# Will this change to a Trainium2 kernel pass its check?

The kernel runs 3 model parts in a row (tinystar, lstm, stablelm) on the 8 cores of one Trainium2 chip. It is written with Tile and Bass and kept as a source tree under src/, which a build step joins into one file. The check builds it, runs it in the instruction-level simulator with the race detector on, and compares the outputs with a reference. The source before the change passes.

## The change

~~~diff
--- a/src/common/norm.py
+++ b/src/common/norm.py
@@ -22,7 +22,7 @@
     nc = k.nc
     for i in range(n):
         s = source(i)
-        if i % 3 == 2:
+        if i % 2:
             nc.scalar.activation(out=out[:, i, :], in_=ps[:, s * P : (s + 1) * P], func=ACT.Identity, scale=gain[:, i : i + 1], bias=bias[:, i : i + 1])
             continue
         k.mark = nc.vector.tensor_scalar(out=out[:, i, :], in0=ps[:, s * P : (s + 1) * P], scalar1=gain[:, i : i + 1], scalar2=bias[:, i : i + 1], op0=ALU.mult, op1=ALU.add)
--- a/src/lstm/plan.py
+++ b/src/lstm/plan.py
@@ -2,7 +2,7 @@
 from src.common.arena import Span
 from src.common.kit import BF16, CORES, F32
 from src.tinystar.config import RUN
-from src.lstm.config import GATES, K, NEXT_ROWS, P, PARTS, ROWS, SEQS, SOURCE_K, STEPS, WIDTH
+from src.lstm.config import GATES, K, NEXT_ROWS, P, ROWS, SEQS, SOURCE_K, STEPS, WIDTH
 LOAD, HAND, LAST = "t1.attend", "hand", "l7"
 def spans():
     out = [
@@ -18,11 +18,10 @@
         Span("l_xT2", [P, CORES, 2, SOURCE_K, RUN], BF16, HAND, LAST),
         Span("l_x_own", [P, ROWS], BF16, HAND, LAST),
         Span("l_next", [NEXT_ROWS, P], BF16, "l1", "l2"),
-        Span("l_y1", [SEQS, STEPS, P], BF16, HAND, LAST),
+        Span("l_y1", [SEQS, STEPS, P], BF16, HAND, "end"),
     ]
     used = ["l0", "l2"] + [f"l{min(s, STEPS - 1)}" for s in range(2, STEPS + 1)]
     out += [Span(f"l_state{s}", [P, K, SEQS], BF16, HAND, used[s]) for s in range(STEPS + 1)]
-    out += [Span("l_y1_all", [SEQS, CORES, (PARTS[1][1] - PARTS[1][0]) * P], BF16, "l7", "end")]
     out += [Span(f"l_mine{s}", [P, SEQS], BF16, HAND, LAST) for s in range(2)]
     out += [Span(f"l_cell{s}", [P, SEQS], F32, HAND, LAST) for s in range(2)]
     out += [Span(f"l_act{s}", [P, 8, SEQS], F32, HAND, LAST) for s in range(2)]
--- a/src/lstm/project.py
+++ b/src/lstm/project.py
@@ -11,16 +11,16 @@
     at, count = s * SEQS, min(SEQS, NEXT_ROWS - s * SEQS)
     if count > 0:
         nc.vector.tensor_copy(a.tile("l_next")[at : at + count, :], ps[0:count, :])
-def buffer(k):
-    return k.nc.dram_tensor("y1_first", [CORES, SEQS, (PARTS[0][1] - PARTS[0][0]) * P], BF16)[:, :, :]
+def buffer(k, part):
+    first, last = PARTS[part]
+    return k.nc.dram_tensor(f"y1_all{part}", [CORES, SEQS, (last - first) * P], BF16)[:, :, :]
 def send(k, part):
     first, last = PARTS[part]
     y1 = k.arena.tile("l_y1")[:, first:last, :].rearrange("p s n -> p (s n)")
     return k.exchange.to_first(f"y1{part}", y1)
 def store(k, part, every):
     first, last = PARTS[part]
-    order = "c p" if part == 0 else "p c"
-    view = k.outs[1].rearrange(f"(s p) (c n) -> {order} s n", p=SEQS, n=P)
+    view = k.outs[1].rearrange("(s p) (c n) -> c p s n", p=SEQS, n=P)
     def rows():
         for s in range(first, last):
             k.nc.sync.dma_start(out=view[:, :, s, :], in_=every[:, :, (s - first) * P : (s - first + 1) * P])
--- a/src/schedule.py
+++ b/src/schedule.py
@@ -6,11 +6,11 @@
 from src.lstm import load as l_load, plan as l_plan, project as l_project, start as l_start, step as l_step
 from src.lstm.config import PAIR, PARTS, STEPS
 from src.stablelm import inputs as s_inputs, load as s_load, plan as s_plan, project as s_project, qkv as s_qkv, rope, score, soft, value
-from src.stablelm.config import CHUNKS, HELD, K as K_BLOCKS, LOADS, SCORES, TURNS, VALUES
+from src.stablelm.config import CHUNKS, HELD, K as K_BLOCKS, LOADS, SCORES, TURNS
 from src.tinystar import attend, ffn, finish, load as t_load, plan as t_plan, project as t_project, qkv as t_qkv
 from src.tinystar.config import LAYERS, P, RUN
 STAGES = ["setup"] + [f"t{i}.{s}" for i in range(LAYERS) for s in ("norm", "qkv", "attend", "proj", "ffn")]
-STAGES += ["hand"] + [f"l{s}" for s in range(STEPS)] + ["svalue", "sproj", "end"]
+STAGES += ["hand"] + [f"l{s}" for s in range(STEPS)] + ["end"]
 def all_spans():
     return consts.spans("setup", "end") + warm.spans("setup", "l7") + stream.spans("setup", "t1.ffn") + t_plan.spans() + l_plan.spans() + s_plan.spans()
 WARM_NORM, WARM_EXCHANGE = 12, 12
@@ -54,38 +54,32 @@
 def lstm(k, y0, y0T, between):
     slots = {n: flat(k.arena.tile(f"l_xT{n[1]}"), 2) for n in ("x1", "x2")}
     slots |= {f"state{s}": k.arena.tile(f"l_state{s}")[:] for s in range(1, STEPS + 1)}
-    slots |= {"x3": k.arena.tile("s_x")[:], "y0": finish.buffer(k), "y10": l_project.buffer(k)}
+    slots |= {"x3": k.arena.tile("s_x")[:], "mixT": flat(k.arena.tile("s_mixT_all"), 2)}
+    slots |= {"y0": finish.buffer(k), "y2": s_project.buffer(k)} | {f"y1{n}": l_project.buffer(k, n) for n in range(len(PARTS))}
     with k.exchange.session(slots), by_hand(k, "PE", "DVE", "ACT", "POOL"):
         l_start.inputs(k, y0T)
         twice = l_start.state(k)
         l_start.own_block(k)
-        k.stream.hold(slots["x2"])
-        states = [k.arena.tile("l_state0")[:]]
+        states, banks = [k.arena.tile("l_state0")[:]], l_step.input_parts(k, 0)
         for s in range(STEPS):
-            if s % PAIR == 0:
-                banks = l_step.input_parts(k, s)
-            if s != HELD:
-                between.loads(s, None)
             if s == 2:
                 l_project.step_rows(k, 1, states[2])
                 s_inputs.gather(k)
             l_step.state_part(k, s, banks, states[s])
             mine, twice = l_step.cell(k, s, banks, twice)
             states.append(l_step.spread(k, s, mine))
-            if s == 3:
-                between.y0 = k.exchange.to_first("y0", y0[:])
+            between.sends(s, y0)
+            between.loads(s, slots["x3"] if s == HELD else None)
             if s not in (0, 2):
                 l_project.step_rows(k, s - 1, states[s])
-            if s == HELD:
-                between.loads(s, slots["x3"])
-            between.step(s)
+            between.first(s)
+            if s % PAIR == 1 and s + 1 < STEPS:
+                banks = l_step.input_parts(k, s + 1)
+            between.then(s)
             if s < 2:
                 warm.products(k, WARM_EXCHANGE, 7)
-            if s == 5:
-                finish.store(k, between.y0)
-            if s == PARTS[0][1]:
-                between.y1 = l_project.send(k, 0)
         l_project.step_rows(k, STEPS - 1, states[STEPS])
+        between.last()
 class Between:
     def __init__(self, k):
         self.k, self.raw = k, {}
@@ -104,36 +98,52 @@
     def turns(self, s):
         for chunk in TURNS.get(s, ()):
             self.turn(chunk)
-    def step(self, s):
+    def sends(self, s, y0):
+        if s == 3:
+            self.y0 = self.k.exchange.to_first("y0", y0[:])
+        if s == 5:
+            finish.store(self.k, self.y0)
+        if s == STEPS - 1:
+            self.y1 = l_project.send(self.k, 0)
+    def first(self, s):
         k = self.k
         if s == 2:
             self.hT = s_qkv.normed(k)
         if s == 3:
-            ps = s_qkv.start(k)
-            s_qkv.products(k, ps, self.hT, range(K_BLOCKS))
-            self.qkv = s_qkv.rows(k, ps)
+            self.ps = s_qkv.start(k)
+            s_qkv.products(k, self.ps, self.hT, range(K_BLOCKS))
+        if s == 5:
+            self.scores(s)
+            self.p = soft.softmax(k, score.stored(k, self.ps))
+    def then(self, s):
+        k = self.k
+        if s == 3:
+            self.qkv = s_qkv.rows(k, self.ps)
             rope.turn(k, self.qkv)
-            self.qd = score.columns(k, self.qkv)
+            self.qd, self.ps = score.columns(k, self.qkv), score.start(k)
             score.new_key(k, self.qkv)
-        if s == 4:
-            self.ps = score.start(k)
-        if s in SCORES:
-            for c in range(*SCORES[s]):
-                score.past(k, self.ps, self.qd, c)
+        self.turns(s)
+        if s in (3, 4):
+            self.scores(s)
         if s == 5:
-            self.p = soft.softmax(k, score.stored(k, self.ps))
             self.new_ps = value.new_part(k, self.qkv)
-            self.pd = value.columns(k, self.p)
+            self.pd, self.ps = value.columns(k, self.p), value.start(k)
         if s == 6:
-            self.ps = value.start(k)
-        if s in VALUES:
-            for c in range(*VALUES[s]):
+            for c in range(CHUNKS):
                 value.past(k, self.ps, self.pd, c)
-        self.turns(s)
-def stablelm(k, begun):
-    for c in range(VALUES[STEPS - 1][1], CHUNKS):
-        value.past(k, begun.ps, begun.pd, c)
-    return value.mix(k, begun.ps, begun.new_ps)
+            self.mixT = value.mix(k, self.ps, self.new_ps)
+            s_load.out_weight(k)
+        if s == 7:
+            s_project.output(k, self.mixT)
+    def scores(self, s):
+        for c in range(*SCORES[s]):
+            score.past(self.k, self.ps, self.qd, c)
+    def last(self):
+        k = self.k
+        y1 = l_project.send(k, 1)
+        s_project.store(k)
+        l_project.store(k, 0, self.y1)
+        l_project.store(k, 1, y1)
 def run(tc, ctx, kit):
     k = kit
     k.arena = Arena(tc, ctx, all_spans(), STAGES)
@@ -145,12 +155,4 @@
     s_load.vectors(k)
     score.clear(k)
     lstm(k, y0, y0T, begun)
-    last = {"y11": k.arena.tile("l_y1_all")[:], "y2": k.arena.tile("s_y2_all")[:], "mixT": flat(k.arena.tile("s_mixT_all"), 2)}
-    with k.exchange.session(last):
-        s_load.out_weight(k)
-        l_project.store(k, 0, begun.y1)
-        mixT = stablelm(k, begun)
-        y1 = l_project.send(k, 1)
-        l_project.store(k, 1, y1)
-        s_project.output(k, mixT)
 
--- a/src/stablelm/config.py
+++ b/src/stablelm/config.py
@@ -13,9 +13,8 @@
 CHUNKS = SEQS // CHUNK
 RAWS = 3
 TURN = 4
-LOADS = {2: (0, 1, 2), 3: (3, 4, 5, 6, 7, 8), 4: (9, 10, 11, 12), 5: (13,), 6: (14, 15)}
+LOADS = {2: (0, 1, 2), 3: (3, 4, 5, 6, 7, 8), 4: (9, 10, 11), 5: (12, 13), 6: (14, 15)}
 TURNS = {2: (0, 1), 3: (2, 3, 4), 4: (5, 6, 7)}
 HELD = 2
-SCORES = {4: (0, 4), 5: (4, 8)}
-VALUES = {6: (0, 4), 7: (4, 7)}
+SCORES = {3: (0, 2), 4: (2, 5), 5: (5, 8)}
 
--- a/src/stablelm/plan.py
+++ b/src/stablelm/plan.py
@@ -4,15 +4,14 @@
 from src.stablelm.config import CHUNK, CHUNKS, HALF, HEAD, HI, K, LO, LOADS, OWN, OWN_WIDTH, P, PAST, RAWS, ROT, SCORES, SEQS, TURNS
 PARAM_ROWS = 2 * K
 def spans():
-    z = "end"
     out = norm.spans("s", HALF, "l2", "l2") + params.spans("s", PARAM_ROWS, "hand", "hand", "l2")
     out += [
         Span("s_w_qkv", [P, K, 3 * OWN_WIDTH], BF16, "t0.attend", "l3"),
-        Span("s_w_o", [P, K, OWN_WIDTH], BF16, "l7", z),
+        Span("s_w_o", [P, K, OWN_WIDTH], BF16, "l6", "l7"),
         Span("s_b_qkv", [1, 3 * OWN_WIDTH], BF16, "hand", "l3"),
         Span("s_turn", [P, 2 * ROT], BF16, "hand", "l3"),
-        Span("s_x", [P, CORES, P], BF16, "hand", z),
-        Span("s_x_own", [P, OWN_WIDTH], BF16, "l2", z),
+        Span("s_x", [P, CORES, P], BF16, "hand", "l2"),
+        Span("s_x_own", [P, OWN_WIDTH], BF16, "l2", "l7"),
         Span("s_hT", [P, K, P], BF16, "l2", "l3"),
         Span("s_qkv", [P, 3 * OWN_WIDTH], F32, "l3", "l5"),
         Span("s_rot", [P, 4, 2 * OWN, ROT], F32, "l3", "l3"),
@@ -23,19 +22,18 @@
         Span("s_sT", [P, SEQS * OWN], F32, "l5", "l5"),
         Span("s_p", [P, LO, OWN, HI], BF16, "l5", "l5"),
         Span("s_e", [P, OWN, LO, HI], F32, "l5", "l5"),
-        Span("s_pd", [P, SEQS, LO, OWN], BF16, "hand", "svalue"),
+        Span("s_pd", [P, SEQS, LO, OWN], BF16, "hand", "l6"),
         Span("s_pv", [P, OWN_WIDTH], BF16, "l5", "l5"),
-        Span("s_mixT", [P, 2, P], BF16, "svalue", "svalue"),
-        Span("s_mix_half", [P, 2, P], F32, "svalue", "svalue"),
-        Span("s_odd", [HEAD, SEQS, OWN], F32, "svalue", "svalue"),
-        Span("s_mixT_all", [P, CORES, 2, P], BF16, "l7", z),
-        Span("s_y2", [P, OWN_WIDTH], BF16, "sproj", z),
-        Span("s_y2_all", [P, CORES, OWN_WIDTH], BF16, "l7", z),
+        Span("s_mixT", [P, 2, P], BF16, "l6", "l6"),
+        Span("s_mix_half", [P, 2, P], F32, "l6", "l6"),
+        Span("s_odd", [HEAD, SEQS, OWN], F32, "l6", "l6"),
+        Span("s_mixT_all", [P, CORES, 2, P], BF16, "hand", "l7"),
+        Span("s_y2", [P, OWN_WIDTH], BF16, "l7", "end"),
     ]
     turned = {c: f"l{s}" for s, chunks in TURNS.items() for c in chunks}
     come = {c: f"l{s}" for s, chunks in LOADS.items() for c in chunks}
     out += [Span(f"s_k{i}", [P, CHUNK, LO * HEAD], BF16, turned[i], "l4" if i < SCORES[4][1] else "l5") for i in range(CHUNKS)]
     out += [Span(f"s_raw{i}", [P, CHUNK, LO * HEAD], BF16, come[i], "l4") for i in range(RAWS)]
-    out += [Span(f"s_v{i}", [P, CHUNK, LO * HEAD], BF16, come[CHUNKS + i], "svalue") for i in range(CHUNKS)]
+    out += [Span(f"s_v{i}", [P, CHUNK, LO * HEAD], BF16, come[CHUNKS + i], "l6") for i in range(CHUNKS)]
     return out
 
--- a/src/stablelm/project.py
+++ b/src/stablelm/project.py
@@ -1,5 +1,7 @@
-from src.common.kit import ALU
-from src.stablelm.config import K, OWN_WIDTH, P
+from src.common.kit import ALU, BF16, CORES
+from src.stablelm.config import K, OWN_WIDTH, P, SEQS
+def buffer(k):
+    return k.nc.dram_tensor("y2_all", [CORES, SEQS, OWN_WIDTH], BF16)[:, :, :]
 def output(k, mixT):
     nc, a = k.nc, k.arena
     ps, w = a.bank(4, [P, OWN_WIDTH]), a.tile("s_w_o")
@@ -7,6 +9,8 @@
         nc.tensor.matmul(ps[:], lhsT=mixT[:, i // 2, i % 2, :], rhs=w[:, i, :], start=i == 0, stop=i == K - 1)
     mine = a.tile("s_y2")
     nc.vector.tensor_tensor(out=mine[:], in0=ps[:], in1=a.tile("s_x_own")[:], op=ALU.add)
-    every = k.exchange.to_first("y2", mine[:])
-    k.exchange.on_first(lambda: nc.sync.dma_start(out=k.outs[2], in_=every.rearrange("p c f -> p (c f)")))
+    k.y2 = k.exchange.to_first("y2", mine[:])
+def store(k):
+    view = k.outs[2].rearrange("b (c n) -> c b n", c=CORES)
+    k.exchange.on_first(lambda: k.nc.sync.dma_start(out=view, in_=k.y2))
 
~~~

## Review

The change moves the stablelm tail into the LSTM session and re-lifetimes many spans. Which stages, calls and orders does the unchanged src/schedule.py hold around lstm?

~~~text
$ cat -n src/schedule.py | sed -n '1,80p'
1	from src.common import consts, stream, warm
2	from src.common.arena import Arena
3	from src.common.exchange import Exchange
4	from src.common.order import by_hand
5	from src.common.stream import Stream
6	from src.lstm import load as l_load, plan as l_plan, project as l_project, start as l_start, step as l_step
7	from src.lstm.config import PAIR, PARTS, STEPS
8	from src.stablelm import inputs as s_inputs, load as s_load, plan as s_plan, project as s_project, qkv as s_qkv, rope, score, soft, value
9	from src.stablelm.config import CHUNKS, HELD, K as K_BLOCKS, LOADS, SCORES, TURNS, VALUES
10	from src.tinystar import attend, ffn, finish, load as t_load, plan as t_plan, project as t_project, qkv as t_qkv
11	from src.tinystar.config import LAYERS, P, RUN
12	STAGES = ["setup"] + [f"t{i}.{s}" for i in range(LAYERS) for s in ("norm", "qkv", "attend", "proj", "ffn")]
13	STAGES += ["hand"] + [f"l{s}" for s in range(STEPS)] + ["svalue", "sproj", "end"]
14	def all_spans():
15	    return consts.spans("setup", "end") + warm.spans("setup", "l7") + stream.spans("setup", "t1.ffn") + t_plan.spans() + l_plan.spans() + s_plan.spans()
16	WARM_NORM, WARM_EXCHANGE = 12, 12
17	def flat(tile, lead):
18	    names = " ".join("abc"[: len(tile.shape) - lead])
19	    return tile[:].rearrange(f"p r {names} -> p r ({names})") if len(tile.shape) > 3 else tile[:]
20	def tinystar(k):
21	    x_in = t_load.tokens(k)
22	    t_load.norms(k)
23	    t_load.weights(k, 0, "kv")
24	    k.stream.hold(x_in[P - RUN :])
25	    t_load.weights(k, 0, "q")
26	    t_load.vectors(k)
27	    with k.exchange.session({f"kv{i}": k.arena.tile(f"t_kv_all{i}")[:] for i in range(LAYERS)}):
28	        for layer in range(LAYERS):
29	            hT = t_qkv.normed(k, layer, 0, 7, x_in if layer == 0 else None)
30	            every = t_qkv.keys_values(k, layer, hT)
31	            if layer == 0:
32	                t_load.mask(k)
33	                t_load.blanks(k)
34	            k.stream.hold(every)
35	            for part in ("o", "up", "down"):
36	                t_load.weights(k, layer, part)
37	            if layer == 0:
38	                s_load.weights(k)
39	                for part in ("kv", "q"):
40	                    t_load.weights(k, 1, part)
41	            else:
42	                l_load.weights(k)
43	            qz, out = t_qkv.queries(k, layer, hT)
44	            warm.products(k, WARM_EXCHANGE, 6, out)
45	            keys, values = t_qkv.spread(k, every)
46	            mixT = attend.attend(k, qz, keys, values)
47	            out = t_project.attention_out(k, layer, mixT)
48	            warm.products(k, WARM_NORM, 4, out)
49	            hT = t_qkv.normed(k, layer, 1, 5)
50	            out = ffn.ffn(k, layer, hT)
51	            if layer + 1 < LAYERS:
52	                warm.products(k, WARM_NORM, 4, out)
53	    return finish.rounded(k)
54	def lstm(k, y0, y0T, between):
55	    slots = {n: flat(k.arena.tile(f"l_xT{n[1]}"), 2) for n in ("x1", "x2")}
56	    slots |= {f"state{s}": k.arena.tile(f"l_state{s}")[:] for s in range(1, STEPS + 1)}
57	    slots |= {"x3": k.arena.tile("s_x")[:], "y0": finish.buffer(k), "y10": l_project.buffer(k)}
58	    with k.exchange.session(slots), by_hand(k, "PE", "DVE", "ACT", "POOL"):
59	        l_start.inputs(k, y0T)
60	        twice = l_start.state(k)
61	        l_start.own_block(k)
62	        k.stream.hold(slots["x2"])
63	        states = [k.arena.tile("l_state0")[:]]
64	        for s in range(STEPS):
65	            if s % PAIR == 0:
66	                banks = l_step.input_parts(k, s)
67	            if s != HELD:
68	                between.loads(s, None)
69	            if s == 2:
70	                l_project.step_rows(k, 1, states[2])
71	                s_inputs.gather(k)
72	            l_step.state_part(k, s, banks, states[s])
73	            mine, twice = l_step.cell(k, s, banks, twice)
74	            states.append(l_step.spread(k, s, mine))
75	            if s == 3:
76	                between.y0 = k.exchange.to_first("y0", y0[:])
77	            if s not in (0, 2):
78	                l_project.step_rows(k, s - 1, states[s])
79	            if s == HELD:
80	                between.loads(s, slots["x3"])
~~~

Those lines showed STAGES, the slots of the LSTM session and the loop up to the HELD loads at line 80. What do the rest of the loop, Between and run do, and where do the stream holds and session ends stand?

~~~text
$ cat -n src/schedule.py | sed -n '80,157p'
80	                between.loads(s, slots["x3"])
81	            between.step(s)
82	            if s < 2:
83	                warm.products(k, WARM_EXCHANGE, 7)
84	            if s == 5:
85	                finish.store(k, between.y0)
86	            if s == PARTS[0][1]:
87	                between.y1 = l_project.send(k, 0)
88	        l_project.step_rows(k, STEPS - 1, states[STEPS])
89	class Between:
90	    def __init__(self, k):
91	        self.k, self.raw = k, {}
92	    def load(self, chunk):
93	        if chunk < CHUNKS:
94	            self.raw[chunk] = s_load.keys(self.k, chunk)
95	        else:
96	            s_load.values(self.k, chunk - CHUNKS)
97	    def turn(self, chunk):
98	        s_load.turn(self.k, chunk, self.raw.pop(chunk))
99	    def loads(self, s, arrived):
100	        if arrived is not None:
101	            self.k.stream.hold(arrived)
102	        for chunk in LOADS.get(s, ()):
103	            self.load(chunk)
104	    def turns(self, s):
105	        for chunk in TURNS.get(s, ()):
106	            self.turn(chunk)
107	    def step(self, s):
108	        k = self.k
109	        if s == 2:
110	            self.hT = s_qkv.normed(k)
111	        if s == 3:
112	            ps = s_qkv.start(k)
113	            s_qkv.products(k, ps, self.hT, range(K_BLOCKS))
114	            self.qkv = s_qkv.rows(k, ps)
115	            rope.turn(k, self.qkv)
116	            self.qd = score.columns(k, self.qkv)
117	            score.new_key(k, self.qkv)
118	        if s == 4:
119	            self.ps = score.start(k)
120	        if s in SCORES:
121	            for c in range(*SCORES[s]):
122	                score.past(k, self.ps, self.qd, c)
123	        if s == 5:
124	            self.p = soft.softmax(k, score.stored(k, self.ps))
125	            self.new_ps = value.new_part(k, self.qkv)
126	            self.pd = value.columns(k, self.p)
127	        if s == 6:
128	            self.ps = value.start(k)
129	        if s in VALUES:
130	            for c in range(*VALUES[s]):
131	                value.past(k, self.ps, self.pd, c)
132	        self.turns(s)
133	def stablelm(k, begun):
134	    for c in range(VALUES[STEPS - 1][1], CHUNKS):
135	        value.past(k, begun.ps, begun.pd, c)
136	    return value.mix(k, begun.ps, begun.new_ps)
137	def run(tc, ctx, kit):
138	    k = kit
139	    k.arena = Arena(tc, ctx, all_spans(), STAGES)
140	    k.stream, k.exchange, k.params = Stream(k), Exchange(k), {}
141	    k.consts = consts.Consts(k)
142	    warm.clear(k)
143	    begun = Between(k)
144	    y0, y0T = tinystar(k)
145	    s_load.vectors(k)
146	    score.clear(k)
147	    lstm(k, y0, y0T, begun)
148	    last = {"y11": k.arena.tile("l_y1_all")[:], "y2": k.arena.tile("s_y2_all")[:], "mixT": flat(k.arena.tile("s_mixT_all"), 2)}
149	    with k.exchange.session(last):
150	        s_load.out_weight(k)
151	        l_project.store(k, 0, begun.y1)
152	        mixT = stablelm(k, begun)
153	        y1 = l_project.send(k, 1)
154	        l_project.store(k, 1, y1)
155	        s_project.output(k, mixT)
~~~

The earlier lines showed to_first and session used on k.exchange. How does src/common/exchange.py place slots, semaphores, sends and the release of receivers?

~~~text
$ cat -n src/common/exchange.py | sed -n '1,80p'
1	from contextlib import contextmanager
2	from concourse.bass import MemoryType
3	from concourse.libnrt import CoreAddress, get_dma_mask_from_physical
4	from concourse.replica_groups import logical_to_physical_core_id
5	from src.common.kit import CORES
6	from src.common.order import ENGINES
7	ARMS = 128
8	GROUPS = [list(range(CORES))]
9	class Exchange:
10	    def __init__(self, k):
11	        self.k, self.cc, self.slots = k, None, {}
12	    @contextmanager
13	    def session(self, slots):
14	        with self.k.tc.collective(replica_groups=GROUPS, shared_outs=list(slots.values()), sems=len(slots)) as cc:
15	            self.cc, self.slots = cc, {n: (ap, sem) for (n, ap), sem in zip(slots.items(), cc.sems)}
16	            yield
17	        self.cc, self.slots = None, {}
18	    def gather(self, name, mine, pattern="R p f -> S p R f"):
19	        out, sem = self.slots[name]
20	        inc = self.cc.remote_dma_broadcast_einops(out, mine, remote_sem=sem, repeat=pattern)
21	        self.cc.wait_inc(sem, inc, acquire=[out])
22	        return out
23	    def to_first(self, name, mine):
24	        out, sem = self.slots[name]
25	        self.k.nc.scalar.dma_start(out=slot(out, 0), in_=mine)
26	        arrived = sum(bin(route(r, r)[1]).count("1") for r in range(1, CORES))
27	        for arm in self.k.tc.SwitchCoreId([ENGINES["POOL"]], n=ARMS):
28	            rank = arm.logical % CORES
29	            if rank:
30	                first, mask = route(arm.logical, rank)
31	                self.cc.remote_dma(slot(out, rank), mine, remote_sem=sem, pid=first.pnc, routing_id=first.rid, dma_engine_mask=mask)
32	            else:
33	                self.cc.wait_inc(sem, arrived, acquire=[out])
34	        return out
35	    def on_first(self, store):
36	        with self.k.tc.issue_after(self.k.stream.last):
37	            for arm in self.k.tc.SwitchCoreId([ENGINES["SP"]], n=ARMS):
38	                if arm.logical % CORES == 0:
39	                    store()
40	def slot(buffer, rank):
41	    return buffer[:, rank] if buffer.space == MemoryType.SB else buffer[rank]
42	def route(logical, rank):
43	    here, there = logical_to_physical_core_id(logical, 0), logical_to_physical_core_id(logical - rank, 0)
44	    return CoreAddress.from_physical(there), get_dma_mask_from_physical(here, there)
~~~

The earlier lines showed that run builds an Arena from all_spans and STAGES. How does src/common/arena.py place spans, pick offsets by lifetime, and hand out PSUM banks?

~~~text
$ cat -n src/common/arena.py | sed -n '1,80p'
1	import random
2	import concourse.bass as bass
3	from concourse import mybir
4	SBUF_LIMIT = 192 * 1024
5	BANK_BYTES = 2048
6	ALIGN = 64
7	WIDTH = {mybir.dt.float32: 4, mybir.dt.int32: 4, mybir.dt.uint32: 4, mybir.dt.bfloat16: 2}
8	def per_partition(shape, dtype):
9	    n = WIDTH[dtype]
10	    for d in shape[1:]:
11	        n *= d
12	    return n
13	class Span:
14	    def __init__(self, name, shape, dtype, first, last, at=None):
15	        self.name, self.shape, self.dtype = name, list(shape), dtype
16	        self.first, self.last, self.at = first, last, at
17	        self.bytes = -(-per_partition(shape, dtype) // ALIGN) * ALIGN
18	def lay(order, live):
19	    done, found = [], {}
20	    for s in order:
21	        a, b = live[s.name]
22	        at = s.at or 0
23	        for lo, hi in sorted((found[o.name], found[o.name] + o.bytes) for o in done if live[o.name][0] <= b and a <= live[o.name][1]):
24	            if at + s.bytes <= lo:
25	                break
26	            assert s.at is None or hi <= at, f"{s.name} is pinned on used bytes"
27	            at = max(at, hi)
28	        found[s.name] = at
29	        done.append(s)
30	    return found, max(found[s.name] + s.bytes for s in order)
31	def place(spans, stages):
32	    index = {s: i for i, s in enumerate(stages)}
33	    live = {s.name: (index[s.first], index[s.last]) for s in spans}
34	    shake, best = random.Random(1), None
35	    for n in range(400):
36	        weight = {s.name: s.bytes * shake.uniform(1 - n / 400, 1) for s in spans}
37	        found, top = lay(sorted(spans, key=lambda s: (s.at is None, -weight[s.name], live[s.name][0])), live)
38	        best = min(best or (top, found), (top, found), key=lambda x: x[0])
39	        if best[0] <= SBUF_LIMIT:
40	            return best[1]
41	    raise AssertionError(f"the plan takes {best[0]} bytes of a partition, {SBUF_LIMIT} are there")
42	class Arena:
43	    def __init__(self, tc, ctx, spans, stages):
44	        assert len({s.name for s in spans}) == len(spans), "two spans share a name"
45	        self.spans = {s.name: s for s in spans}
46	        self.offsets = place(spans, stages)
47	        self.sbuf = ctx.enter_context(tc.tile_pool(name="arena", bufs=1))
48	        self.psum = ctx.enter_context(tc.tile_pool(name="banks", bufs=1, space=bass.MemoryType.PSUM))
49	        self.made, self.count = {}, 0
50	    def tile(self, name):
51	        if name not in self.made:
52	            s = self.spans[name]
53	            self.made[name] = self.sbuf.tile(s.shape, s.dtype, name=name, tag=name, offset=self.offsets[name])
54	        return self.made[name]
55	    def fresh(self, name, shape=None, dtype=None):
56	        s = self.spans[name]
57	        self.count += 1
58	        shape, dtype = shape or s.shape, dtype or s.dtype
59	        assert per_partition(shape, dtype) <= s.bytes, f"{name}: {shape} does not fit"
60	        label = f"{name}_{self.count}"
61	        return self.sbuf.tile(list(shape), dtype, name=label, tag=label, offset=self.offsets[name])
62	    def bank(self, number, shape, dtype=mybir.dt.float32):
63	        self.count += 1
64	        n = per_partition(shape, dtype)
65	        assert number * BANK_BYTES + n <= 8 * BANK_BYTES
66	        label = f"bank{number}_{self.count}"
67	        return self.psum.tile(list(shape), dtype, name=label, tag=label, offset=number * BANK_BYTES)
~~~

Those lines showed a placement by stage spans (arena.py 18-41), a POOL branch with a receiver wait for arrived counts (exchange.py 26-33), and by_hand over four engines. Hazards to follow: shared bytes, shared banks, POOL order of sends and waits, slot counts, SP queue order. Which banks and POOL instructions does src/lstm/step.py use?

~~~text
$ cat -n src/lstm/step.py | sed -n '1,80p'
1	from src.common.kit import ACT, ALU
2	from src.lstm.config import BANKS, F, G, I, K, O, P, PAIR, SEQS, SOURCE_K
3	from src.lstm.start import rows
4	def input_parts(k, s):
5	    nc, a, out = k.nc, k.arena, []
6	    for b, gates in enumerate(BANKS):
7	        ps = a.bank(b, [P, len(gates), PAIR * SEQS])
8	        out.append(ps)
9	        for n, g in enumerate(gates):
10	            for i in range(K):
11	                at = 0
12	                for piece, count in rows(k, i % SOURCE_K, s * SEQS, PAIR * SEQS):
13	                    start = n == i == at == 0
14	                    nc.tensor.matmul(ps[:, n, at : at + count], lhsT=a.tile("l_w_in")[:, i, g, :], rhs=piece, start=start, stop=False, skip_group_check=True)
15	                    at += count
16	    return out
17	def of_step(ps, s):
18	    at = s % PAIR * SEQS
19	    return ps[:, :, at : at + SEQS]
20	def state_part(k, s, banks, state):
21	    nc, w = k.nc, k.arena.tile("l_w_back")
22	    for ps, gates in zip(banks, BANKS):
23	        for n, g in enumerate(gates):
24	            for i in range(K):
25	                nc.tensor.matmul(of_step(ps, s)[:, n, :], lhsT=w[:, i, g, :], rhs=state[:, i, :], start=False, stop=False, skip_group_check=True)
26	def cell(k, s, banks, twice):
27	    nc, a = k.nc, k.arena
28	    gate = {g: of_step(ps, s)[:, n, :] for ps, gates in zip(banks, BANKS) for n, g in enumerate(gates)}
29	    act, new, mine = a.fresh(f"l_act{s % 2}"), a.fresh(f"l_cell{(s + 1) % 2}"), a.fresh(f"l_mine{s % 2}")
30	    x, y, t, so = (act[:, n, :] for n in range(4, 8))
31	    def tanh(g):
32	        out = act[:, g, :]
33	        nc.scalar.activation(out=out, in_=gate[g], func=ACT.Tanh, scale=1.0 if g == G else 0.5, bias=a.tile("l_bias")[:, g : g + 1])
34	        return out
35	    g, i = tanh(G), tanh(I)
36	    nc.vector.scalar_tensor_tensor(out=y, in0=i, scalar=1.0, in1=g, op0=ALU.add, op1=ALU.mult)
37	    nc.vector.scalar_tensor_tensor(out=x, in0=tanh(F), scalar=1.0, in1=twice[:], op0=ALU.add, op1=ALU.mult)
38	    nc.vector.scalar_tensor_tensor(out=new[:], in0=x, scalar=0.5, in1=y, op0=ALU.mult, op1=ALU.add)
39	    o = tanh(O)
40	    nc.scalar.activation(out=t, in_=new[:], func=ACT.Tanh, scale=0.5)
41	    nc.vector.tensor_scalar(out=so, in0=o, scalar1=0.5, scalar2=0.5, op0=ALU.mult, op1=ALU.add)
42	    nc.vector.tensor_tensor(out=mine[:], in0=so, in1=t, op=ALU.mult)
43	    return mine, new
44	def spread(k, s, mine):
45	    return k.exchange.gather(f"state{s + 1}", mine[:])
~~~

arena.py 62-67 showed that bank() makes a new PSUM tile at a fixed bank offset with no lifetime check of its own. Which banks does each call in src take, and where are they made?

~~~text
$ grep -rnE 'bank\(|BANK|start=True|PARTS|PAIR\b|self_banks' src
src/tinystar/mix.py:9:    bank = a.bank(6 + pair % 2, [P, 512])
src/tinystar/project.py:9:        k.nc.tensor.matmul(ps[:, lo:hi], lhsT=k.consts.ones[:], rhs=bias[:, lo:hi], start=True, stop=False)
src/tinystar/project.py:20:    ps = k.arena.bank(0, [P, WIDTH])
src/tinystar/finish.py:8:    ps = a.bank(5, [P, WIDTH], BF16)
src/tinystar/ffn.py:9:    rows = a.bank(6, [P, WIDTH])
src/tinystar/ffn.py:13:        ps = a.bank(c % 4, [P, per, P])
src/tinystar/attend.py:8:        ps = k.arena.bank(3 * (pair % 2) + b, [128, cols])
src/tinystar/qkv.py:7:    ps = a.bank(bank, [P, WIDTH], BF16)
src/tinystar/qkv.py:15:    ps = a.bank(2, [P, P])
src/tinystar/qkv.py:25:    ps = a.bank(0, [P, KW, P])
src/tinystar/qkv.py:44:    ps = a.bank(3, [P, BLOCKS, CHUNKS, HEAD], BF16)
src/schedule.py:7:from src.lstm.config import PAIR, PARTS, STEPS
src/schedule.py:65:            if s % PAIR == 0:
src/schedule.py:86:            if s == PARTS[0][1]:
src/common/params.py:21:        ps = a.bank(bank, [P, total], BF16)
src/common/warm.py:9:    zeros, ps = k.arena.tile("zeros"), k.arena.bank(bank, [P, COLS])
src/common/warm.py:12:            k.nc.tensor.matmul(ps[:], lhsT=zeros[:, 0:P], rhs=zeros[:], start=True, stop=True)
src/common/arena.py:5:BANK_BYTES = 2048
src/common/arena.py:62:    def bank(self, number, shape, dtype=mybir.dt.float32):
src/common/arena.py:65:        assert number * BANK_BYTES + n <= 8 * BANK_BYTES
src/common/arena.py:67:        return self.psum.tile(list(shape), dtype, name=label, tag=label, offset=number * BANK_BYTES)
src/lstm/step.py:2:from src.lstm.config import BANKS, F, G, I, K, O, P, PAIR, SEQS, SOURCE_K
src/lstm/step.py:6:    for b, gates in enumerate(BANKS):
src/lstm/step.py:7:        ps = a.bank(b, [P, len(gates), PAIR * SEQS])
src/lstm/step.py:12:                for piece, count in rows(k, i % SOURCE_K, s * SEQS, PAIR * SEQS):
src/lstm/step.py:18:    at = s % PAIR * SEQS
src/lstm/step.py:22:    for ps, gates in zip(banks, BANKS):
src/lstm/step.py:28:    gate = {g: of_step(ps, s)[:, n, :] for ps, gates in zip(banks, BANKS) for n, g in enumerate(gates)}
src/lstm/config.py:6:PARTS = ((0, 6), (6, 8))
src/lstm/config.py:10:BANKS = ((G, I), (F,), (O,))
src/lstm/config.py:11:PAIR = 2
src/lstm/start.py:25:    ps = a.bank(7, [P, K + 2, SEQS], BF16)
src/lstm/project.py:2:from src.lstm.config import K, NEXT_ROWS, P, PARTS, SEQS
src/lstm/project.py:5:    ps = a.bank(3, [SEQS, P])
src/lstm/project.py:6:    nc.tensor.matmul(ps[:], lhsT=k.consts.ones[:, :SEQS], rhs=a.tile("l_b_o")[:], start=True, stop=False)
src/lstm/project.py:15:    return k.nc.dram_tensor("y1_first", [CORES, SEQS, (PARTS[0][1] - PARTS[0][0]) * P], BF16)[:, :, :]
src/lstm/project.py:17:    first, last = PARTS[part]
src/lstm/project.py:21:    first, last = PARTS[part]
src/lstm/plan.py:5:from src.lstm.config import GATES, K, NEXT_ROWS, P, PARTS, ROWS, SEQS, SOURCE_K, STEPS, WIDTH
src/lstm/plan.py:25:    out += [Span("l_y1_all", [SEQS, CORES, (PARTS[1][1] - PARTS[1][0]) * P], BF16, "l7", "end")]
(53 lines in all)
~~~

The changed schedule calls value.start at step 5 and value.past and value.mix at step 6. Which tiles, banks and engines do new_part, columns, start, past and mix in src/stablelm/value.py use?

~~~text
$ cat -n src/stablelm/value.py | sed -n '1,80p'
1	from src.common.kit import ALU, BF16, F32
2	from src.stablelm.config import CHUNK, CHUNKS, HEAD, HI, LO, OWN, OWN_WIDTH, P, SEQS
3	from src.stablelm.soft import WEIGHT
4	def columns(k, p):
5	    nc, a = k.nc, k.arena
6	    ps, pd = a.bank(7, [P, LO, SEQS], BF16), a.tile("s_pd")
7	    for lo in range(LO):
8	        nc.tensor.transpose(ps[:, lo, :], p[:, lo].rearrange("p h s -> p (h s)"), k.consts.ident[:])
9	    for h in range(OWN):
10	        rows = slice(HI * h, HI * (h + 1))
11	        nc.vector.tensor_copy(pd[rows, :, :, h], ps[rows].rearrange("p l b -> p b l"))
12	    return pd
13	def new_part(k, qkv):
14	    nc, a = k.nc, k.arena
15	    pv = a.tile("s_pv")
16	    view = lambda t: t.rearrange("p (h e) -> p h e", e=HEAD)
17	    share = a.tile("s_new")[:, WEIGHT, :].unsqueeze(2).to_broadcast([P, OWN, HEAD])
18	    nc.vector.tensor_tensor(out=view(pv[:]), in0=view(qkv[:, 2 * OWN_WIDTH :]), in1=share, op=ALU.mult)
19	    ps = a.bank(6, [P, 2, SEQS], BF16)
20	    for n in range(2):
21	        nc.tensor.transpose(ps[:, n, :], pv[:, n * P : (n + 1) * P], k.consts.ident[:])
22	    return ps
23	def start(k):
24	    return k.arena.bank(4, [P, SEQS, 2, OWN])
25	def past(k, ps, pd, chunk):
26	    v = k.arena.tile(f"s_v{chunk}")
27	    for b in range(CHUNK):
28	        s = chunk * CHUNK + b
29	        for pair in range(LO // 2):
30	            cols = slice(2 * pair, 2 * pair + 2)
31	            k.nc.tensor.matmul(ps[:, s], lhsT=v[:, b, pair * P : (pair + 1) * P], rhs=pd[:, s, cols, :], start=pair == 0, stop=pair == 1)
32	def mix(k, past_ps, new_ps):
33	    nc, a = k.nc, k.arena
34	    odd, half, mine = a.tile("s_odd"), a.tile("s_mix_half"), a.tile("s_mixT")
35	    nc.vector.tensor_copy(odd[:], past_ps[HEAD:P, :, 1, :])
36	    by_pair = lambda t: t.rearrange("p s (n h2) -> p h2 n s", h2=2)
37	    for h2 in range(2):
38	        nc.vector.tensor_tensor(out=half[h2 * HEAD : (h2 + 1) * HEAD], in0=by_pair(past_ps[0:HEAD, :, 0, :])[:, h2], in1=by_pair(odd[:])[:, h2], op=ALU.add)
39	    nc.vector.tensor_tensor(out=mine[:], in0=half[:], in1=new_ps[:], op=ALU.add)
40	    return k.exchange.gather("mixT", mine[:].rearrange("p n s -> p (n s)")).rearrange("p c (n s) -> p c n s", n=2)
~~~

Those lines put input_parts on banks 0 to 2, step_rows on 3, value columns on 7, new_part on 6, value.start on 4; PARTS is (0,6),(6,8) and PAIR 2. Which banks do the other stablelm files take, and with which tiles and arguments?

~~~text
$ grep -rnE 'bank\(|a\.tile\(|arena\.tile\(|fresh\(|ring\(|take\(' src/stablelm
src/stablelm/soft.py:6:    ps, new, e, p = a.bank(4, [P, OWN, PAST]), a.tile("s_new"), a.tile("s_e"), a.tile("s_p")
src/stablelm/score.py:4:    k.nc.gpsimd.memset(k.arena.tile("s_qd")[:], 0.0)
src/stablelm/score.py:5:    k.nc.gpsimd.memset(k.arena.tile("s_pd")[:], 0.0)
src/stablelm/score.py:8:    prod = a.tile("s_prod")
src/stablelm/score.py:10:    nc.vector.tensor_reduce(out=a.tile("s_new")[:, 0, :], in_=prod[:].rearrange("p (h e) -> p h e", e=HEAD), axis=AX.X, op=ALU.add)
src/stablelm/score.py:13:    q, qd = a.tile("s_q"), a.tile("s_qd")
src/stablelm/score.py:15:    ps = a.bank(6, [P, 2, SEQS], BF16)
src/stablelm/score.py:24:    return k.arena.bank(7, [P, SEQS, OWN])
src/stablelm/score.py:26:    keys = k.arena.tile(f"s_k{chunk}")[:].rearrange("p b (l two) -> p b two l", two=2)
src/stablelm/score.py:32:    sT = k.arena.tile("s_sT")
src/stablelm/inputs.py:5:    every = k.exchange.gather("x3", k.arena.tile("l_next")[:])
src/stablelm/inputs.py:8:    k.nc.sync.dma_start(out=k.arena.tile("s_x_own")[:], in_=src.rearrange("p c f -> p (c f)"))
src/stablelm/project.py:5:    ps, w = a.bank(4, [P, OWN_WIDTH]), a.tile("s_w_o")
src/stablelm/project.py:8:    mine = a.tile("s_y2")
src/stablelm/project.py:9:    nc.vector.tensor_tensor(out=mine[:], in0=ps[:], in1=a.tile("s_x_own")[:], op=ALU.add)
src/stablelm/rope.py:7:    spread = lambda at: a.tile("s_turn")[:, at : at + ROT].unsqueeze(1).to_broadcast([P, 2 * OWN, ROT])
src/stablelm/rope.py:8:    cos, sin, t = spread(0), spread(ROT), a.tile("s_rot")
src/stablelm/value.py:6:    ps, pd = a.bank(7, [P, LO, SEQS], BF16), a.tile("s_pd")
src/stablelm/value.py:15:    pv = a.tile("s_pv")
src/stablelm/value.py:17:    share = a.tile("s_new")[:, WEIGHT, :].unsqueeze(2).to_broadcast([P, OWN, HEAD])
src/stablelm/value.py:19:    ps = a.bank(6, [P, 2, SEQS], BF16)
src/stablelm/value.py:24:    return k.arena.bank(4, [P, SEQS, 2, OWN])
src/stablelm/value.py:26:    v = k.arena.tile(f"s_v{chunk}")
src/stablelm/value.py:34:    odd, half, mine = a.tile("s_odd"), a.tile("s_mix_half"), a.tile("s_mixT")
src/stablelm/load.py:7:    bias, turn = k.arena.tile("s_b_qkv"), k.arena.tile("s_turn")
src/stablelm/load.py:13:    tile = k.arena.tile("s_w_qkv")
src/stablelm/load.py:17:    tile = k.arena.tile("s_w_o")
src/stablelm/load.py:23:    raw = k.arena.fresh(f"s_raw{chunk % RAWS}")
src/stablelm/load.py:27:    out = k.arena.tile(f"s_k{chunk}")
src/stablelm/load.py:32:    tile = k.arena.tile(f"s_v{chunk}")
src/stablelm/qkv.py:7:    unit = norm.centre(k, "s", a.tile("s_x")[:].rearrange("p c f -> p (c f)"), HALF, EPS, 512)
src/stablelm/qkv.py:8:    ps = a.bank(6, [P, HALF], BF16)
src/stablelm/qkv.py:10:    hT, p = a.tile("s_hT"), k.params["s"]
src/stablelm/qkv.py:14:    ps, bias = k.arena.bank(4, [P, 3 * OWN_WIDTH]), k.arena.tile("s_b_qkv")
src/stablelm/qkv.py:19:    w = k.arena.tile("s_w_qkv")
src/stablelm/qkv.py:24:    out = k.arena.tile("s_qkv")
~~~

The loads of between.loads go through k.stream and on_first issues after k.stream.last (exchange.py 36). What wait does hold in src/common/stream.py put before later loads, and on which engine do they issue?

~~~text
$ cat -n src/common/stream.py | sed -n '1,45p'
1	from src.common.arena import Span
2	from src.common.kit import BF16
3	from src.common.order import behind
4	SLOTS, SLOT_ELEMS = 16, 3072
5	DEPTH = 3
6	def spans(first, last):
7	    return [Span(f"ring{i}", [128, SLOT_ELEMS], BF16, first, last) for i in range(SLOTS)]
8	def corner(ap):
9	    return ap[(slice(0, 1),) * len(ap.shape)]
10	class Stream:
11	    def __init__(self, k):
12	        self.k, self.live, self.gate, self.last = k, {}, None, None
13	        self.slots = self.loads = 0
14	        self.sems = [k.tc.alloc_semaphore(f"stream{i}") for i in range(DEPTH)]
15	    def hold(self, arrived):
16	        self.gate = arrived
17	    def load(self, tile, *parts):
18	        k, sem = self.k, self.sems[self.loads % DEPTH]
19	        if self.gate is not None:
20	            k.nc.gpsimd.tensor_copy(out=corner(tile[:]), in_=corner(self.gate))
21	            self.gate = None
22	        with k.tc.tile_critical(name=f"load{self.loads}", done={(sem, 16 * len(parts)): [tile[:]]}) as section:
23	            for out, src in parts:
24	                k.nc.sync.dma_start(out=out, in_=src).then_inc(sem, 16)
25	        if self.last is not None:
26	            behind(k, section, self.last, "stream order")
27	        self.last = section
28	        self.loads += 1
29	    def ring(self, name, shape, *parts):
30	        tile = self.k.arena.fresh(f"ring{self.slots % SLOTS}", shape, BF16)
31	        self.slots += 1
32	        self.load(tile, *[(tile[:] if cut is None else tile[:, cut], src) for cut, src in parts])
33	        self.live[name] = tile
34	    def take(self, name):
35	        return self.live.pop(name)
~~~

The stablelm spans now end s_x at l2, and the gather at step 2 goes through src/stablelm/inputs.py. Which source does s_x_own load from?

~~~text
$ cat -n src/stablelm/inputs.py | sed -n '1,20p'
1	import concourse.bass as bass
2	from src.common.kit import CORES
3	from src.stablelm.config import OWN_WIDTH, P
4	def gather(k):
5	    every = k.exchange.gather("x3", k.arena.tile("l_next")[:])
6	    blocks = OWN_WIDTH // P
7	    src = every.rearrange("p (c b) f -> p c (b f)", b=blocks)[:, bass.ds(k.pid % (CORES // blocks), 1), :]
8	    k.nc.sync.dma_start(out=k.arena.tile("s_x_own")[:], in_=src.rearrange("p c f -> p (c f)"))
~~~

Those lines showed that s_x_own is copied from s_x within step 2 (inputs.py 5-8). Where in the Tile sources are collective, wait_inc, SwitchCoreId, issue_after, manual_schedule and tile_critical defined?

~~~text
$ grep -rnE 'def (collective|_collective\w*|wait_inc|SwitchCoreId|issue_after|manual_schedule|tile_critical|remote_dma\w*)\b|class (TileCollective|_?Collective\w*|TileCC\w*)' lib/concourse
(library or docs, not printed)
~~~

It is still open how long a collective holds its slots. The grep showed _collective_dealloc at lib/concourse/tile.py 2559 and SwitchCoreId at 2623. What does the exit of a session wait for, and does it touch the shared tiles again?

~~~text
$ cat -n lib/concourse/tile.py | sed -n '2555,2624p'
(library or docs, not printed)
~~~

The exit (tile.py 2559-2576) frees slots and checks the entry barrier; it touches no shared tile. The old sessions take 2, 13 and 3 slots, the new ones 2 and 16; the limit that 16 slots must meet was not printed, so that hazard stays open. Does the check of the changed kernel pass?

## Verdict

1. The change folds the closing session into the LSTM session, moves value.past, mix and output to steps 6 and 7, and sends y11 and y2 to DRAM.
2. Bytes: arena.py 18-29 separates spans whose stages meet. s_x is last read in step 2 (inputs.py 5-8, qkv.py 7, the hold), s_k0 to s_k4 by step 4, s_v in step 6, so the new ends fit. Session exit (tile.py 2559-2576) does not touch s_x.
3. Each new tile on a PSUM bank follows the last use of the old one in program order.
4. POOL: in program order mixT is sent before state8, and state8 before the exchange of y10. Core 0 sends state5 and later states behind its receiver part for y0 (step 3, exchange.py 23-34), but the other cores' y0 sends stand ahead of those states, so they close no cycle.
5. Dropped hold of x2: LOADS has no entry before step 2, where x3 replaces that gate.
6. Open: the 16 slots of the session (exchange.py 14) against the limit on sems, whose number was not printed. Also open: the fit under 192 KiB, though s_v4 leaves stage l4 and likely lowers its peak. Both likely hold.
7. The heaviest risk is the slot limit; it likely comes out well.

Forecast: passes.

## The check

~~~text
tile_stack_tinystar_lstm_stablelm.py: 39 modules, 1236 lines
Relative error of output 0 in the simulator: 4.514e-03
Relative error of output 1 in the simulator: 4.790e-03
Relative error of output 2 in the simulator: 5.901e-03
1 passed
~~~

## What the pass rests on

The run passed with relative errors 4.514e-03, 4.790e-03 and 5.901e-03, so none of the open hazards fired. The change moved input_parts from the head of the even step forward into the odd step before it, still behind that step's cell, on banks 0 to 2 that the old pair holds until then. Where do these lines now stand in src/schedule.py?

~~~text
$ cat -n src/schedule.py | sed -n '54,84p'
54	def lstm(k, y0, y0T, between):
55	    slots = {n: flat(k.arena.tile(f"l_xT{n[1]}"), 2) for n in ("x1", "x2")}
56	    slots |= {f"state{s}": k.arena.tile(f"l_state{s}")[:] for s in range(1, STEPS + 1)}
57	    slots |= {"x3": k.arena.tile("s_x")[:], "mixT": flat(k.arena.tile("s_mixT_all"), 2)}
58	    slots |= {"y0": finish.buffer(k), "y2": s_project.buffer(k)} | {f"y1{n}": l_project.buffer(k, n) for n in range(len(PARTS))}
59	    with k.exchange.session(slots), by_hand(k, "PE", "DVE", "ACT", "POOL"):
60	        l_start.inputs(k, y0T)
61	        twice = l_start.state(k)
62	        l_start.own_block(k)
63	        states, banks = [k.arena.tile("l_state0")[:]], l_step.input_parts(k, 0)
64	        for s in range(STEPS):
65	            if s == 2:
66	                l_project.step_rows(k, 1, states[2])
67	                s_inputs.gather(k)
68	            l_step.state_part(k, s, banks, states[s])
69	            mine, twice = l_step.cell(k, s, banks, twice)
70	            states.append(l_step.spread(k, s, mine))
71	            between.sends(s, y0)
72	            between.loads(s, slots["x3"] if s == HELD else None)
73	            if s not in (0, 2):
74	                l_project.step_rows(k, s - 1, states[s])
75	            between.first(s)
76	            if s % PAIR == 1 and s + 1 < STEPS:
77	                banks = l_step.input_parts(k, s + 1)
78	            between.then(s)
79	            if s < 2:
80	                warm.products(k, WARM_EXCHANGE, 7)
81	        l_project.step_rows(k, STEPS - 1, states[STEPS])
82	        between.last()
83	class Between:
84	    def __init__(self, k):
~~~

02-tile.md 184 is about the order that manual_schedule fixes for each listed engine. Do these lines say what happens when the written order of an engine asks a tile for bytes whose last user stands behind it on that engine?

~~~text
$ cat -n docs/trainium-docs/programming-models/02-tile.md | sed -n '182,214p'
(library or docs, not printed)
~~~

schedule.py 76-77 place the next input_parts behind state_part and cell of the odd step. The section on manual schedule in 02-tile.md says that, for an engine listed in such a region, the compile stops with a deadlock if the written order puts an instruction in need of a pool slot ahead of the one instruction of that engine which would free the slot. Does the check stop there if the next input_parts stands ahead of state_part?

The gate tiles of the next pair of steps likely have to follow the odd step's state_part on PE. input_parts takes banks 0 to 2 (step.py 6-7), where state_part of the odd step still accumulates into the old pair. by_hand keeps PE in written order. With input_parts(s + 1) written ahead of state_part(s), its first write waits for the last use of the old pair, and part of that use is state_part(s), which stands behind it on PE. The build should then find no instruction that can run and stop with a deadlock on tile slots.

~~~diff
--- a/src/schedule.py
+++ b/src/schedule.py
@@ -65,6 +65,7 @@
             if s == 2:
                 l_project.step_rows(k, 1, states[2])
                 s_inputs.gather(k)
+            ahead = l_step.input_parts(k, s + 1) if s % PAIR == 1 and s + 1 < STEPS else banks
             l_step.state_part(k, s, banks, states[s])
             mine, twice = l_step.cell(k, s, banks, twice)
             states.append(l_step.spread(k, s, mine))
@@ -74,7 +75,7 @@
                 l_project.step_rows(k, s - 1, states[s])
             between.first(s)
             if s % PAIR == 1 and s + 1 < STEPS:
-                banks = l_step.input_parts(k, s + 1)
+                banks = ahead
             between.then(s)
             if s < 2:
                 warm.products(k, WARM_EXCHANGE, 7)
~~~

Deadlock at the build: Tile's scheduler likely stops at step 1, where input_parts for step 2 on PE waits for banks 0 to 2 of the first pair, which state_part and cell of step 1 still have to use.

~~~text
tile_stack_tinystar_lstm_stablelm.py: 39 modules, 1237 lines
E   concourse.bass_interp.DeadlockException: Deadlock detected!
E   Tile s_raw1_238_2612 (needed by I-4428, InstRemoteWaitInc from src/common/stream.py:22) is waiting for a slot of tag 's_raw1_238' (without tag= or offset=, a tile's tag is its name) of pool 'arena' (bufs=1); live tiles on the bytes of that tag's free slots: s_raw1_225_2308.
E   Tile s_raw2_239_2617 (needed by I-4433, InstRemoteWaitInc from src/common/stream.py:22) is waiting for a slot of tag 's_raw2_239' (without tag= or offset=, a tile's tag is its name) of pool 'arena' (bufs=1); live tiles on the bytes of that tag's free slots: s_raw2_226_2313.
E   Tile bank0_212_2096 (needed by I-2097, InstMatmult from src/lstm/step.py:14) is waiting for a slot of tag 'bank0_212' (without tag= or offset=, a tile's tag is its name) of pool 'banks' (bufs=1); live tiles on the bytes of that tag's free slots: bank0_205_2001.
E   If tiles on the same bytes must be live at the same time, give one of them other bytes, for example with offset= or a larger ring window.
Core 0 deadlocked waiting for tile slot s_raw1_238_2612 (space=SB, bytes=1048576, tag=Some("s_raw1_238_arena_99")) in I-4428
Core 0 deadlocked waiting for tile slot s_raw2_239_2617 (space=SB, bytes=1048576, tag=Some("s_raw2_239_arena_99")) in I-4433
Core 0 deadlocked waiting for tile slot bank0_212_2096 (space=PSUM, bytes=262144, tag=Some("bank0_212_banks_102")) in I-2097
(cores stuck: [0]; every core's waits and its program are in check.log)
1 failed
~~~

## Why

src/lstm/step.py puts every pair's gate tiles on PSUM banks 0 to 2, and state_part and cell still use the old ones in the odd step. Inside by_hand, PE keeps its written order. The changed src/schedule.py writes input_parts(s + 1) after both, and passed. With input_parts written ahead of state_part, the build stopped: a matmul of step.py:14 needed bank0_212 while bank0_205 was live on its bytes. The runs do not isolate the s_raw1 and s_raw2 waits in that message, the new spans, the sends to DRAM or the 16 semaphores.

In these runs, with PE in written order and the banks shared, the next pair's input_parts held when written after the odd step's state_part and cell, and failed at the build when written ahead of both.

Read before the verdict: src/schedule.py:1-80, src/schedule.py:80-157, src/common/exchange.py:1-80, src/common/arena.py:1-80, src/lstm/step.py:1-80, src/stablelm/value.py:1-80, src/common/stream.py:1-45, src/stablelm/inputs.py:1-20, lib/concourse/tile.py:2555-2624.
